# Will this change to a Trainium2 kernel pass its check?

The kernel runs 3 model parts in a row (eva02, sana, gemma270) on the 8 cores of one Trainium2 chip. It is written with Tile and Bass and kept as a source tree under src/, which a build step joins into one file. The check builds it, runs it in the instruction-level simulator with the race detector on, and compares the outputs with a reference. The source before the change passes.

## The change

~~~diff
--- a/src/common/consts.py
+++ b/src/common/consts.py
@@ -29,9 +29,8 @@
         s.dve.wait(s.dve, n)
         for p in (0, 64):
             s.dve.sig(nc.vector.memset(self.first[p:p + 1, :], 1.0))
-        s.uses(self.first)
     def cast(self, s, i):
         s.dve.wait_dma(self.landed[i], 16)
-        s.uses(self.full, self.half, self.small)
+        s.uses(self.full, self.half)
         return s.dve.sig(self.nc.vector.tensor_copy(self.half[:, i], self.full[:, i]))
 
--- a/src/eva02/attention.py
+++ b/src/eva02/attention.py
@@ -17,38 +17,36 @@
     pr.read[6], pr.read[7] = b[0:1], b[1:2]
     pr.scale((K, 0), a)
     pr.scale((Q, 0))
-    pr.part((V, 0), (0, 1), eight)
+    pr.part((K, 1), every, (0, 1, 2, 3, 4))
     pr.turn((K, 0))
     pr.turn((Q, 0))
-    pr.part((V, 0), (2, 3), (0, 1, 2))
+    pr.part((K, 1), every, (5, 6, 7))
     mx.pairs.read = {2: a, 0: pr.read[0] + pr.read[1]}
     for u in ((K, 0), (Q, 0)):
         s.pe.wait(*pr.turned[u])
     mx.unit(0, 0, 2)
-    pr.part((V, 0), (2, 3), (3, 4, 5, 6, 7))
+    pr.scale((K, 1), b)
+    pr.part((Q, 1), every, (0, 1, 2))
     mx.unit(1, 0, 0)
-    pr.part((K, 1), every, (0, 1, 2))
+    pr.part((Q, 1), every, (3, 4))
+    pr.turn((K, 1))
     mx.unit(2, 0, 2)
-    pr.part((K, 1), every, (3, 4, 5))
+    pr.part((Q, 1), every, (5, 6, 7))
+    env.stream.lift("start", s, s.pe, pr.last)
     mx.unit(3, 0, 0)
-    pr.part((K, 1), every, (6, 7))
-    pr.scale((K, 1), b)
-    pr.part((Q, 1), every, (0, 1, 2, 3))
-    pr.turn((K, 1))
-    pr.part((Q, 1), every, (4, 5))
+    pr.part((V, 0), (0, 1), eight)
     s.pe.wait(*pr.turned[K, 1])
     mx.unit(0, 1, 2)
-    pr.part((Q, 1), every, (6, 7))
-    env.stream.lift("start", s, s.pe, pr.last)
+    pr.scale((Q, 1))
+    pr.part((V, 0), (2, 3), eight)
     mx.unit(1, 1, 0)
-    pr.scale((Q, 1))
-    pr.part((V, 1), every, (0, 1, 2))
+    pr.part((V, 1), every, (0, 1))
+    pr.turn((Q, 1))
+    mx.unit(2, 1, 2)
+    pr.part((V, 1), every, (2, 3))
     pr.values(0, 6)
-    mx.unit(2, 1, 2)
-    pr.turn((Q, 1))
-    pr.part((V, 1), every, (3, 4))
     mx.unit(3, 1, 0)
-    pr.part((V, 1), every, (5, 6, 7))
+    pr.part((V, 1), every, (4, 5, 6, 7))
     mx.pairs.read[1] = pr.read[2]
     mx.pairs.read[3] = pr.read[6] + pr.read[7]
 def run(env, s, t):
--- a/src/eva02/layer.py
+++ b/src/eva02/layer.py
@@ -1,4 +1,7 @@
 from src.eva02 import attention, gate, hidden, mlp_in, own_norm
+def load(env, t):
+    with env.lanes.section("e_load") as s:
+        own_norm.load(env, s, t, lambda n: env.ins["eva02_" + n])
 def run(env, t, ex):
     section, g = env.lanes.section, lambda n: env.ins["eva02_" + n]
     with section("e_norm") as s:
--- a/src/eva02/own_norm.py
+++ b/src/eva02/own_norm.py
@@ -5,7 +5,20 @@
 from src.common.warm import spin
 from src.eva02.config import EPS, half
 from src.eva02.tables import expand
-def loads(env, s, t, g):
+def load(env, s, t, g):
+    nc, c = env.nc, env.consts
+    zero = s.pool.sig(nc.gpsimd.memset(t["m_row"][:], 0.0))
+    s.pool.sig(nc.gpsimd.memset(t["parts"][:], 0.0))
+    queues(env, s, t, g)
+    c.start(s)
+    s.pe.wait(s.dve, s.dve.n)
+    spin(nc, s, env.arena, 3, c.ones, t["m_row"][:, 0:512], 1, [(s.pool, zero)])
+    s.pool.wait_dma(env.sem("x3"), 16)
+    s.pool.sig(nc.gpsimd.memset(t["m_row"][0:1, 0:1], 0.0))
+    s.hold(s.pool, s.pool.n, t["parts"])
+    s.hold(s.pool, zero, t["m_row"])
+    s.reads(t["x4"], t["vrow"], t["angles"], t["x_own"], env.rows.tile, c.full, c.half, c.small, c.first)
+def queues(env, s, t, g):
     nc, c = env.nc, env.consts
     x = lambda i: nc.sync.dma_start(out=t["x4"][:, i], in_=g("x")[i * 128:i * 128 + 128, :]).then_inc(env.sem(f"x{i}"), 16)
     def row(at, n, name):
@@ -54,13 +67,8 @@
         return s.dve, s.dve.sig(self.nc.vector.tensor_scalar(out=out, in0=src, scalar1=m["mv"][:, 1:2], scalar2=m["rs"][:, 0:1], op0=ADD, op1=MULT))
 def run(env, s, t, g):
     nc, ar, c, x = env.nc, env.arena, env.consts, t["x4"]
-    loads(env, s, t, g)
-    c.start(s)
-    zero = s.pool.sig(nc.gpsimd.memset(t["m_row"][:], 0.0))
-    s.hold(s.pool, s.pool.sig(nc.gpsimd.memset(t["parts"][:], 0.0)), t["parts"])
     expand(env, s, t)
-    s.pe.wait(s.dve, s.dve.n)
-    warm = lambda n: spin(nc, s, ar, 3, c.ones, t["m_row"][:, 0:512], n, [(s.pool, zero)])
+    warm = lambda n: spin(nc, s, ar, 3, c.ones, t["m_row"][:, 0:512], n, [])
     norms = {i: RowNorm(env, s, f"e_a{i}", EPS) for i in (0, 2, 3)}
     norms[1] = ActNorm(env, s, "e_a1", EPS, x[:, 1], t["junk"][:])
     pe_read, act_read = {}, {}
@@ -94,14 +102,15 @@
     norms[1].finish()
     s.pe.wait(s.dve, c.cast(s, 0))
     chunk(2, 0)
+    columns(env, s, t)
     turn(0)
+    warm(2)
     chunk(2, 1)
     norms[2].finish()
     evacuate(0)
-    columns(env, s, t)
     gains(env, s, t, range(0, 4))
     turn(1)
-    warm(2)
+    warm(1)
     chunk(3, 0, 1)
     evacuate(1)
     norms[3].finish()
@@ -119,7 +128,7 @@
     added()
     c.cast(s, 1)
     nc.scalar.preload_act_table_set("natural_log_exp_and_others")
-    s.uses(t["m_row"], x, t["xh"], t["junk"], t["x_own"], env.rows.tile, t["angles"], t["vrow"])
+    s.uses(t["m_row"], x, t["xh"], t["junk"], t["angles"], t["vrow"])
 def columns(env, s, t):
     nc, ps = env.nc, env.arena.bank(6)[:, 0:16]
     s.pe.wait_dma(env.sem("vrow"), 32)
--- a/src/eva02/project.py
+++ b/src/eva02/project.py
@@ -1,7 +1,7 @@
 from src.common.ops import FN, MULT
 from src.eva02.config import half
 Q, K, V = 0, 1, 2
-BANK = {(K, 0): 0, (Q, 0): 1, (V, 0): 2, (K, 1): 3, (Q, 1): 2, (V, 1): 3}
+BANK = {(K, 0): 0, (Q, 0): 1, (K, 1): 2, (Q, 1): 3, (V, 0): 2, (V, 1): 3}
 TURN = {(K, 0): 6, (Q, 0): 7, (K, 1): 6, (Q, 1): 7}
 class Projections:
     def __init__(self, env, s, t, gained):
--- a/src/schedule.py
+++ b/src/schedule.py
@@ -42,6 +42,7 @@
     env.stream.then("h_mlp", lambda s: cache.load_values(env, s, t, 0))
     env.stream.then("stats", lambda s: cache.load_values(env, s, t, 1))
     y0, y1 = (Gathered(env, f"y{i}", t[n], w, outs[i]) for i, (n, w) in enumerate((("y", 1024), ("y1", 1152))))
+    eva02_layer.load(env, t)
     with exchange.opened(env.tc, t, [y0.rows, y1.rows]) as cc, env.tc.manual_schedule(engines={mybir.EngineType.Pool}):
         ex = exchange.Exchange(env.tc, cc)
         sana_layer.enter_section(env, t, ex, eva02_layer.run(env, t, ex))
~~~

## Review

The diff moves the loads and the constants start of src/eva02/own_norm.py into a new section e_load, adds a spin there, and drops several uses. This look reads the start of own_norm.py before the change: which tiles, queues and semaphores do the loads touch, and what does run order after them?

~~~text
$ cat -n src/eva02/own_norm.py | sed -n '1,75p'
1	import concourse.bass as bass
2	from src.common.linear import accumulate
3	from src.common.norm import RowNorm
4	from src.common.ops import ADD, FN, MULT
5	from src.common.warm import spin
6	from src.eva02.config import EPS, half
7	from src.eva02.tables import expand
8	def loads(env, s, t, g):
9	    nc, c = env.nc, env.consts
10	    x = lambda i: nc.sync.dma_start(out=t["x4"][:, i], in_=g("x")[i * 128:i * 128 + 128, :]).then_inc(env.sem(f"x{i}"), 16)
11	    def row(at, n, name):
12	        nc.scalar.dma_start(out=t["vrow"][:, at:at + n], in_=g(name)[:].unsqueeze(0)).then_inc(env.sem("vrow" + "2" * (at >= 2048)), 16)
13	    c.load(nc.scalar, 0)
14	    row(0, 1024, "g_a")
15	    row(1024, 1024, "b_a")
16	    for i, n in enumerate("qkv"):
17	        row(2048 + 128 * i, 128, f"b_{n}")
18	    nc.scalar.preload_act_table_set("abs_reciprocal_sqrt_and_small")
19	    for i in range(3):
20	        x(i)
21	    env.stream.pump(s, 1)
22	    x(3)
23	    env.stream.pump(s, 2)
24	    pid = nc.sync.partition_id()
25	    for i, n in enumerate(("cos", "sin")):
26	        for part in range(2):
27	            first = pid % 2 * 512 if part == 0 else 512 - pid % 2 * 512
28	            src = g(n)[bass.ds(first, 512), :].rearrange("(t p) c -> p t c", p=128)
29	            nc.sync.dma_start(out=t["angles"][:, i, part * 4:part * 4 + 4], in_=src).then_inc(env.sem(f"angles{i}"), 16)
30	    c.load(nc.sync, 1)
31	    nc.sync.dma_start(out=t["x_own"][:], in_=g("x")[bass.ds(pid // 2 * 128, 128), :]).then_inc(env.sem("x_own"), 16)
32	    env.vec_a.load(s, nc.sync, True)
33	    env.rows.load(nc.sync)
34	    env.vec_b.load(s, nc.sync, False)
35	class ActNorm:
36	    def __init__(self, env, s, site, eps, x, junk):
37	        self.nc, self.s, self.m, self.eps, self.x, self.junk = env.nc, s, env.norms[site], env.consts.eps[eps], x, junk
38	        self.width = x.shape[-1]
39	        s.uses(*self.m.values())
40	    def mean(self):
41	        mv = self.m["mv"]
42	        a = self.s.act.sig(self.nc.scalar.activation(out=self.junk, in_=self.x, func=FN.Identity, accum_out=mv[:, 0:1]))
43	        self.s.act.wait(self.s.act, a)
44	        self.minus = self.s.act.sig(self.nc.scalar.mul(mv[:, 1:2], mv[:, 0:1], -1.0 / self.width))
45	    def finish(self):
46	        nc, s, m = self.nc, self.s, self.m
47	        s.act.wait(s.act, self.minus)
48	        a = s.act.sig(nc.scalar.activation(out=self.junk, in_=self.x, func=FN.Square, bias=m["mv"][:, 1:2], scale=1.0, accum_out=m["st"][:, 0:1]))
49	        s.act.wait(s.act, a)
50	        self.ready = s.act.sig(nc.scalar.activation(out=m["rs"][:], in_=m["st"][:, 0:1], func=FN.Abs_reciprocal_sqrt, bias=self.eps, scale=1.0 / self.width))
51	    def apply(self, out, src):
52	        s, m = self.s, self.m
53	        s.dve.wait(s.act, self.ready)
54	        return s.dve, s.dve.sig(self.nc.vector.tensor_scalar(out=out, in0=src, scalar1=m["mv"][:, 1:2], scalar2=m["rs"][:, 0:1], op0=ADD, op1=MULT))
55	def run(env, s, t, g):
56	    nc, ar, c, x = env.nc, env.arena, env.consts, t["x4"]
57	    loads(env, s, t, g)
58	    c.start(s)
59	    zero = s.pool.sig(nc.gpsimd.memset(t["m_row"][:], 0.0))
60	    s.hold(s.pool, s.pool.sig(nc.gpsimd.memset(t["parts"][:], 0.0)), t["parts"])
61	    expand(env, s, t)
62	    s.pe.wait(s.dve, s.dve.n)
63	    warm = lambda n: spin(nc, s, ar, 3, c.ones, t["m_row"][:, 0:512], n, [(s.pool, zero)])
64	    norms = {i: RowNorm(env, s, f"e_a{i}", EPS) for i in (0, 2, 3)}
65	    norms[1] = ActNorm(env, s, "e_a1", EPS, x[:, 1], t["junk"][:])
66	    pe_read, act_read = {}, {}
67	    def chunk(i, *hs):
68	        s.dve.wait_dma(env.sem(f"x{i}"), 16)
69	        for h in hs:
70	            norms[i].chunk(x[:, i, half(h)])
71	    def turn(i):
72	        xh = t["xh"][:, i % 2]
73	        if i > 1:
74	            s.dve.wait(s.pe, pe_read[i - 2])
75	        s.pe.wait(*norms[i].apply(xh, x[:, i]))
~~~

Lines 55-63 show that run loaded, started the constants, cleared m_row and parts and defined warm inside one section; the queues are sync and scalar. The diff splits this into two sections using s.hold, s.reads and s.uses. Where in src are these section methods and the users of the section defined?

~~~text
$ grep -rnE 'def (section|hold|uses|reads|sig|wait|wait_dma|lift|then|pump|spin|opened|bank|enter_section|manual|start|cast|load)\b' src
src/sana/layer.py:23:def enter_section(env, t, ex, loads):
src/common/rowbias.py:15:    def load(self, queue):
src/common/rowbias.py:19:    def wait(self, s):
src/common/warm.py:1:def spin(nc, s, arena, bank, lhsT, rhs, n, ready):
src/common/arena.py:23:    def bank(self, i):
src/common/stream.py:17:    def then(self, name, load):
src/common/stream.py:19:    def lift(self, name, s, lane, count):
src/common/stream.py:36:    def pump(self, s, upto=None, after=None):
src/common/lanes.py:5:    def sig(self, inst):
src/common/lanes.py:9:    def wait(self, other, n):
src/common/lanes.py:13:    def wait_dma(self, sem, n):
src/common/lanes.py:21:    def hold(self, lane, n, *tensors):
src/common/lanes.py:26:    def uses(self, *tensors):
src/common/lanes.py:28:    def reads(self, *tensors):
src/common/lanes.py:46:    def section(self, name):
src/common/consts.py:21:    def load(self, queue, i):
src/common/consts.py:23:    def start(self, s):
src/common/consts.py:33:    def cast(self, s, i):
src/common/vectors.py:12:    def load(self, s, queue, clear):
src/common/exchange.py:46:def opened(tc, t, rows):
src/build.py:158:def load(name):
~~~

The grep placed the section methods in src/common/lanes.py at lines 5 to 46. This look reads that file: what do uses, reads and hold do for a tile, which semaphores does each section get, and what orders one section after another?

~~~text
$ cat -n src/common/lanes.py | sed -n '1,75p'
1	from contextlib import contextmanager
2	class Lane:
3	    def __init__(self, eng, sem):
4	        self.eng, self.sem, self.n, self.seen = eng, sem, 0, {}
5	    def sig(self, inst):
6	        inst.then_inc(self.sem, 1)
7	        self.n += 1
8	        return self.n
9	    def wait(self, other, n):
10	        if n > self.seen.get(id(other), 0):
11	            self.seen[id(other)] = n
12	            self.eng.wait_ge(other.sem, n)
13	    def wait_dma(self, sem, n):
14	        self.eng.wait_ge(sem, n)
15	class Section:
16	    def __init__(self, nc, sems):
17	        self.pe, self.act, self.dve, self.pool = (
18	            Lane(e, s) for e, s in zip((nc.tensor, nc.scalar, nc.vector, nc.gpsimd), sems)
19	        )
20	        self.done, self.all, self.read, self.late, self.norm_read = {}, [], [], [], {}
21	    def hold(self, lane, n, *tensors):
22	        self.done.setdefault((lane.sem, n), []).extend(t[:] for t in tensors)
23	    def hold_all(self, waits, *tensors):
24	        for w in waits:
25	            self.hold(*w, *tensors)
26	    def uses(self, *tensors):
27	        self.all.extend(tensors)
28	    def reads(self, *tensors):
29	        self.read.extend(tensors)
30	    def close(self):
31	        first = max(self.pe.n - 1, 1)
32	        for tensor, given in self.late:
33	            if not given():
34	                self.hold(self.pe, first, tensor)
35	        self.hold(self.dve, 1, *self.read)
36	        lanes = [x for x in (self.pe, self.act, self.dve, self.pool) if x.n]
37	        for x in lanes:
38	            self.hold(x, x.n, *self.all)
39	        return self.done
40	class Lanes:
41	    def __init__(self, tc):
42	        self.tc = tc
43	        self.sets = [[tc.alloc_semaphore(f"{e}{i}") for e in ("pe", "act", "dve", "pool")] for i in range(2)]
44	        self.turn = 0
45	    @contextmanager
46	    def section(self, name):
47	        s = Section(self.tc.nc, self.sets[self.turn])
48	        self.turn ^= 1
49	        done = {}
50	        with self.tc.tile_critical(name=name, done=done):
51	            yield s
52	            done.update(s.close())
~~~

The same grep placed spin at src/common/warm.py line 1, which the new e_load section of the diff calls on bank 3 with m_row as operand. This look reads that file: which instructions does spin issue, which waits does it place, and does it signal the pe lane or claim the bank or m_row?

~~~text
$ cat -n src/common/warm.py | sed -n '1,20p'
1	def spin(nc, s, arena, bank, lhsT, rhs, n, ready):
2	    for w in ready:
3	        s.pe.wait(*w)
4	    width = rhs.shape[-1]
5	    for _ in range(n):
6	        v = nc.tensor.matmul(arena.bank(bank)[:, 0:width], lhsT, rhs, start=True, stop=True)
7	    return s.pe.sig(v)
~~~

lanes.py lines 40-52 alternate two semaphore sets per section; close adds read tiles at dve 1 and used tiles at the end of each lane that signalled. warm.py issues n matmuls reading the operand, signals only pe, and nothing makes pool wait on pe. The new late pool memset of m_row therefore matters: what do the docs say of how the race detector orders accesses?

~~~text
$ grep -rnE '[Rr]ace.?detect|data race|happens.before|vector.clock' docs
(library or docs, not printed)
~~~

The docs grep pointed to docs/trainium-docs pages that each name a kind of unordered pair which the detector reports: raw-Bass Pool sequences (gpsimd page line 145), an accumulating DMA and a second access to its bytes that nothing orders (DMA page line 529) and two engines on one PSUM bank and quadrant (PSUM page line 206). It did not show its implementation. The diff edits start and cast in src/common/consts.py: what do they wait for, and what may order pe against pool's later memset?

~~~text
$ cat -n src/common/consts.py | sed -n '1,40p'
1	import numpy as np
2	from src.common.ops import BF16, F32
3	def tables():
4	    t = np.zeros((128, 2, 128), np.float32)
5	    t[:, 0, :] = np.eye(128)
6	    for i in range(0, 128, 2):
7	        t[i + 1, 1, i] = -1.0
8	        t[i, 1, i + 1] = 1.0
9	    return t
10	class Consts:
11	    def __init__(self, tc, arena):
12	        self.nc = tc.nc
13	        self.full = arena.place("tables_f", [128, 2, 128], F32, "consts", 0)
14	        self.half = arena.place("tables_b", [128, 3, 128], BF16, "consts", 1024)
15	        self.small = arena.place("small", [128, 8], F32, "consts", 1792)
16	        self.ident, self.rot, self.ones = (self.half[:, i, :] for i in range(3))
17	        self.first = arena.place("first_rows", [128, 128], BF16, "consts", 6528)
18	        self.eps = {1e-6: self.small[:, 0:1], 1e-5: self.small[:, 1:2]}
19	        self.landed = [tc.alloc_semaphore(f"tables{i}") for i in range(2)]
20	        self.tables = self.nc.inline_tensor(tables(), name="tables")
21	    def load(self, queue, i):
22	        queue.dma_start(out=self.full[:, i], in_=self.tables[:, i, :]).then_inc(self.landed[i], 16)
23	    def start(self, s):
24	        nc = self.nc
25	        for v, ap in self.eps.items():
26	            nc.vector.memset(ap, v)
27	        nc.vector.memset(self.half[:, 2, :], 1.0)
28	        n = s.dve.sig(nc.vector.memset(self.first[:], 0.0))
29	        s.dve.wait(s.dve, n)
30	        for p in (0, 64):
31	            s.dve.sig(nc.vector.memset(self.first[p:p + 1, :], 1.0))
32	        s.uses(self.first)
33	    def cast(self, s, i):
34	        s.dve.wait_dma(self.landed[i], 16)
35	        s.uses(self.full, self.half, self.small)
36	        return s.dve.sig(self.nc.vector.tensor_copy(self.half[:, i], self.full[:, i]))
~~~

consts.py lines 23-31 signal dve three times, for the clear of first_rows and then for its two one-rows; no line there makes dve or pool wait on pe. The done map is handed to tile_critical at lanes.py line 50. What do the docs say of done in tile_critical, its entry waits and tiles it leaves out?

~~~text
$ grep -rnE 'done=|tile_critical' docs/trainium-docs/programming-models/02-tile.md
(library or docs, not printed)
~~~

The docs grep pointed to docs/trainium-docs/programming-models/02-tile.md lines 118-160, which say that Tile puts no waits between the instructions of one body and that done gives the semaphore value at which the body is finished with a listed tile. This look reads them: what is kept for tiles left out, and what does the next section wait for at entry?

~~~text
$ cat -n docs/trainium-docs/programming-models/02-tile.md | sed -n '116,168p'
(library or docs, not printed)
~~~

02-tile.md lines 118 and 153-160 showed that Tile puts no waits between the instructions of one body, that with done a body instruction waits for earlier work on its tensors, that later code which depends on what the body does with a listed tile waits for that tile's value, and that Tile retains the drains and warns if done does not list every tensor written in the context or placed through alloc_sbuf_tensor_at, or if the body has a sem_clear or dma_reset. The diff releases m_row at pool zero though a second memset follows. Where in src is m_row allocated, and who else reads or writes it?

~~~text
$ grep -rnE 'm_row|"parts"|spin\(|warm\(' src
src/sana/mlp.py:26:    spin(nc, s, ar, 0, env.consts.ident, t["mixT"][:].rearrange("p a b -> p (a b)")[:, 0:512], 7, [])
src/sana/enter.py:21:    spin(nc, s, ar, 7, env.consts.ident, t["hidT"][:, 0, 0:4, :].rearrange("p a b -> p (a b)"), 6, [])
src/common/warm.py:1:def spin(nc, s, arena, bank, lhsT, rhs, n, ready):
src/common/exchange.py:4:NAMES = ("h0", "h1", "mix", "h_mlp", "stats", "part", "h_s", "states", "h2_s", "part_s", "tokens", "x2", "parts", "y0", "y1", "sent")
src/common/exchange.py:45:    return [t[n][:] for n in ("b", "own", "h2T_par", "stat_par", "part_in", "hT_s_par", "every", "h2T_s_par", "part_s_in", "x_in", "x2_all", "parts")]
src/gemma270/layer.py:30:    ex.to_first("parts", lambda rank: t["parts"][:, rank, :], t["part"][:])
src/gemma270/layer.py:31:    for _ in ex.on_first("parts", t["parts"][:, 1:8, :]):
src/gemma270/mlp.py:55:    p = s.pe.sig(accumulate(nc, s, ar.bank(7)[:, 0:80], [(env.consts.ident, t["parts"][:, r, :] if r else t["part"][:]) for r in range(8)]))
src/gemma270/plan.py:16:           "x_in": ([128, 8, 10], BF16, "land", 15904), "x2_all": ([128, 8, 10], F32, "land", 16064), "parts": ([128, 8, 80], BF16, "land", 16384)}
src/eva02/mixing.py:22:            v = nc.tensor.matmul(self.ar.pairs[pair][:, half(h)], self.c.first[ROWS[h], :], t["m_row"][ROWS[h], c5], start=False, stop=True)
src/eva02/plan.py:39:    "m_row": ([128, 1024], BF16, "cache", 24576),
src/eva02/attention.py:95:    names = ("expand", "a0", "a1", "b", "w_gain", "gain", "bias", "raw", "trig", "turn", "qk", "val", "probs", "m_row", "max_part", "max_neg")
src/eva02/scores.py:38:        n = s.dve.sig(nc.vector.tensor_copy(t["m_row"][0:1, c5], ps[0:1, :]))
src/eva02/scores.py:39:        a = s.act.sig(nc.scalar.copy(t["m_row"][64:65, c5], ps[64:65, :]))
src/eva02/hidden.py:45:    spin(nc, s, ar, 0, env.consts.ident, t["h2T"][:].rearrange("p a b -> p (a b)")[:, 0:512], 8, [])
src/eva02/hidden.py:49:    spin(nc, s, ar, 0, env.consts.ident, t["h2T"][:].rearrange("p a b -> p (a b)")[:, 0:512], 2, [])
src/eva02/own_norm.py:59:    zero = s.pool.sig(nc.gpsimd.memset(t["m_row"][:], 0.0))
src/eva02/own_norm.py:60:    s.hold(s.pool, s.pool.sig(nc.gpsimd.memset(t["parts"][:], 0.0)), t["parts"])
src/eva02/own_norm.py:63:    warm = lambda n: spin(nc, s, ar, 3, c.ones, t["m_row"][:, 0:512], n, [(s.pool, zero)])
src/eva02/own_norm.py:104:    warm(2)
src/eva02/own_norm.py:122:    s.uses(t["m_row"], x, t["xh"], t["junk"], t["x_own"], env.rows.tile, t["angles"], t["vrow"])
src/eva02/mlp_in.py:19:    env.stream.lift("mix", s, s.pe, spin(nc, s, ar, 5, c.ident, t["x_own"][:, 0:512], 11, []))
src/eva02/mlp_in.py:31:    spin(nc, s, ar, 5, env.consts.ident, t["own"][:].rearrange("p a b -> p (a b)")[:, 0:512], 7, [])
~~~

src/eva02/plan.py line 39 gives m_row 128 rows by 1024 columns, so the spin over columns 0:512 covers the cell that the new pool memset writes. Any order could come only through the x3 DMA, issued on sync after stream.pump. This look reads src/common/stream.py: does pump make sync wait on pe or on anything after the spin?

~~~text
$ cat -n src/common/stream.py | sed -n '1,60p'
1	from src.common.arena import BF16, SLOTS, SLOT
2	class Load:
3	    def __init__(self, shape, parts):
4	        self.shape, self.parts = shape, parts
5	class Stream:
6	    def __init__(self, tc, arena):
7	        self.nc, self.arena = tc.nc, arena
8	        self.filled = [tc.alloc_semaphore(f"filled{i}") for i in range(SLOTS)]
9	        self.level = [0] * SLOTS
10	        self.slots = [arena.place(f"slot{i}", [128, SLOT // 2], BF16, "ring", i * SLOT) for i in range(SLOTS)]
11	        self.fences, self.extras = {}, {}
12	        self.loads, self.issued, self.taken, self.credit, self.target = [], 0, 0, {}, {}
13	    def add(self, loads):
14	        self.loads += loads
15	    def fence(self, name):
16	        self.fences[name] = len(self.loads)
17	    def then(self, name, load):
18	        self.extras[name] = load
19	    def lift(self, name, s, lane, count):
20	        del self.fences[name]
21	        self.pump(s, after=(lane, count))
22	        if name in self.extras:
23	            self.extras[name](s)
24	    def slot(self, n):
25	        return self.slots[n % SLOTS]
26	    def view(self, n):
27	        shape = self.loads[n].shape
28	        size = 1
29	        for d in shape:
30	            size *= d
31	        flat = self.slot(n)[:, 0:size]
32	        if len(shape) == 1:
33	            return flat
34	        names = " ".join("abc"[:len(shape)])
35	        return flat.rearrange(f"p ({names}) -> p {names}", **dict(zip("abc", shape)))
36	    def pump(self, s, upto=None, after=None):
37	        if after:
38	            self.nc.sync.wait_ge(after[0].sem, after[1])
39	        while self.issued < min([upto or len(self.loads), len(self.loads), *self.fences.values()]):
40	            n = self.issued
41	            if n >= SLOTS:
42	                if n - SLOTS not in self.credit:
43	                    return
44	                lane, count = self.credit[n - SLOTS]
45	                if lane is not None:
46	                    self.nc.sync.wait_ge(lane.sem, count)
47	            view = self.view(n)
48	            for pick, src in self.loads[n].parts:
49	                self.nc.sync.dma_start(out=pick(view), in_=src).then_inc(self.filled[n % SLOTS], 16)
50	                self.level[n % SLOTS] += 16
51	            self.target[n] = self.level[n % SLOTS]
52	            s.hold(s.pe, max(s.pe.n, 1), self.slot(n))
53	            self.issued += 1
54	    def peek(self, n):
55	        return self.view(n)
56	    def landed(self, n):
57	        return self.filled[n % SLOTS], self.target[n]
58	    def take(self, s):
59	        n = self.taken
60	        self.taken += 1
~~~

stream.py lines 36-53 show sync waiting only for after or for a credit past SLOTS, so no line there makes the x3 DMA follow the spin. The diff also reorders parts in src/eva02/attention.py and moves BANK in src/eva02/project.py. This look reads project.py: do part and turn guard bank reuse in any order?

~~~text
$ cat -n src/eva02/project.py | sed -n '1,75p'
1	from src.common.ops import FN, MULT
2	from src.eva02.config import half
3	Q, K, V = 0, 1, 2
4	BANK = {(K, 0): 0, (Q, 0): 1, (V, 0): 2, (K, 1): 3, (Q, 1): 2, (V, 1): 3}
5	TURN = {(K, 0): 6, (Q, 0): 7, (K, 1): 6, (Q, 1): 7}
6	class Projections:
7	    def __init__(self, env, s, t, gained):
8	        self.env, self.s, self.t, self.gained = env, s, t, gained
9	        self.nc, self.ar, self.c = env.nc, env.arena, env.consts
10	        self.raw, self.scaled, self.rotated, self.turned, self.read = {}, {}, {}, {}, {}
11	        self.w = t["w_gain"]
12	    def part(self, u, tiles, ks):
13	        s, (i, ch) = self.s, u
14	        if tiles[0] == ks[0] == 0:
15	            for w in self.read.get(BANK[u], ()):
16	                s.pe.wait(*w)
17	        if i == V:
18	            s.pe.wait(s.dve, self.gained)
19	        first, end = tiles[0], tiles[-1] + 1
20	        out = self.ar.bank(BANK[u]).rearrange("p (j c) -> p j c", j=4)[:, first:end]
21	        src = self.t["b"][:, first:end] if ch else self.t[f"a{first // 2}"]
22	        for k in ks:
23	            v = self.nc.tensor.matmul(out, self.w[:, i, k, :], src[:, :, k, :], start=first == k == 0, stop=end == 4 and k == 7)
24	        if end == 4 and k == 7:
25	            self._raw(u, v)
26	    def _raw(self, u, last):
27	        nc, s, (i, ch) = self.nc, self.s, u
28	        self.last = s.pe.sig(last)
29	        s.act.wait(s.pe, self.last)
30	        out = self.t["raw"][:, i, half(ch)]
31	        self.raw[u] = s.act.sig(nc.scalar.activation(out=out, in_=self.ar.bank(BANK[u]), func=FN.Identity, bias=self.t["bias"][:, i:i + 1], scale=1.0))
32	        self.read[BANK[u]] = [(s.act, self.raw[u])]
33	    def scale(self, u, ready=()):
34	        nc, s, t, (i, ch), b = self.nc, self.s, self.t, u, len(self.scaled) % 2
35	        for x in ready:
36	            s.dve.wait(*x)
37	        s.dve.wait(s.act, self.raw[u])
38	        if b in self.rotated:
39	            s.dve.wait(s.pe, self.rotated[b])
40	        raw = t["raw"][:, i, half(ch)].unsqueeze(1).to_broadcast([128, 2, 512])
41	        self.scaled[u] = b, s.dve.sig(nc.vector.tensor_tensor(out=t["turn"][:, b], in0=raw, in1=t["trig"][:, :, half(ch)], op=MULT))
42	    def turn(self, u):
43	        nc, s, (i, ch), bank, (b, ready) = self.nc, self.s, u, TURN[u], self.scaled[u]
44	        for w in self.read.get(bank, ()):
45	            s.pe.wait(*w)
46	        s.pe.wait(s.dve, ready)
47	        for j, m in enumerate((self.c.ident, self.c.rot)):
48	            v = nc.tensor.matmul(self.ar.bank(bank), m, self.t["turn"][:, b, j], start=j == 0, stop=j == 1)
49	        self.rotated[b] = s.pe.sig(v)
50	        s.act.wait(s.pe, self.rotated[b])
51	        self.turned[u] = (s.act, s.act.sig(nc.scalar.copy(self.t["qk"][:, i, half(ch)], self.ar.bank(bank))))
52	        self.read[bank] = [self.turned[u]]
53	    def values(self, ch, bank):
54	        nc, s, t = self.nc, self.s, self.t
55	        s.pe.wait(s.act, self.raw[V, ch])
56	        for w in self.read.get(bank, ()):
57	            s.pe.wait(*w)
58	        for j in range(4):
59	            col = ch * 512 + j * 128
60	            v = nc.tensor.transpose(self.ar.bank16(bank)[:, j * 128:j * 128 + 128], t["raw"][:, V, col:col + 128], self.c.ident)
61	        p = s.pe.sig(v)
62	        s.act.wait(s.pe, p)
63	        out = t["val"][:, ch * 4:ch * 4 + 4].rearrange("p a b -> p (a b)")
64	        self.read[bank] = [(s.act, s.act.sig(nc.scalar.copy(out, self.ar.bank16(bank)[:, 0:512])))]
~~~

project.py lines 12-25 show part waiting for bank readers at its first tile and, for V, the gain; turn waits for readers of banks 6 and 7. No wait for tile b stands in part. The diff moves a K chunk 1 part ahead of both turns. This look reads src/eva02/attention.py: what do a and b hold, and does pe wait for b there?

~~~text
$ cat -n src/eva02/attention.py | sed -n '1,58p'
1	from src.eva02.mixing import Mixing
2	from src.eva02.own_norm import value_gains
3	from src.eva02.pairs import Pairs
4	from src.eva02.project import K, Q, V, Projections
5	from src.eva02.scores import Maxima
6	from src.eva02.tables import tables
7	BEHIND = {1: [(4, 1)], 2: [(5, 0)], 3: [(5, 1), (6, 0)], 4: [(6, 1)], 5: [(7, 0)], 6: [(7, 1)]}
8	SCORES = {1: (0, 1), 9: (9, 10), 10: (), 11: (11, 12), 12: (), 13: (13, 14), 14: (), 16: ()}
9	PRODUCTS = {9: (8, 9), 10: (), 11: (10, 11), 12: (), 13: (12, 13), 14: (), 15: (14, 15), 16: ()}
10	def projections(env, s, t, pr, mx):
11	    every, eight = range(4), range(8)
12	    for i in (K, Q):
13	        pr.part((i, 0), (0, 1), eight)
14	    a, b = tables(env, s, t)
15	    for i in (K, Q):
16	        pr.part((i, 0), (2, 3), eight)
17	    pr.read[6], pr.read[7] = b[0:1], b[1:2]
18	    pr.scale((K, 0), a)
19	    pr.scale((Q, 0))
20	    pr.part((V, 0), (0, 1), eight)
21	    pr.turn((K, 0))
22	    pr.turn((Q, 0))
23	    pr.part((V, 0), (2, 3), (0, 1, 2))
24	    mx.pairs.read = {2: a, 0: pr.read[0] + pr.read[1]}
25	    for u in ((K, 0), (Q, 0)):
26	        s.pe.wait(*pr.turned[u])
27	    mx.unit(0, 0, 2)
28	    pr.part((V, 0), (2, 3), (3, 4, 5, 6, 7))
29	    mx.unit(1, 0, 0)
30	    pr.part((K, 1), every, (0, 1, 2))
31	    mx.unit(2, 0, 2)
32	    pr.part((K, 1), every, (3, 4, 5))
33	    mx.unit(3, 0, 0)
34	    pr.part((K, 1), every, (6, 7))
35	    pr.scale((K, 1), b)
36	    pr.part((Q, 1), every, (0, 1, 2, 3))
37	    pr.turn((K, 1))
38	    pr.part((Q, 1), every, (4, 5))
39	    s.pe.wait(*pr.turned[K, 1])
40	    mx.unit(0, 1, 2)
41	    pr.part((Q, 1), every, (6, 7))
42	    env.stream.lift("start", s, s.pe, pr.last)
43	    mx.unit(1, 1, 0)
44	    pr.scale((Q, 1))
45	    pr.part((V, 1), every, (0, 1, 2))
46	    pr.values(0, 6)
47	    mx.unit(2, 1, 2)
48	    pr.turn((Q, 1))
49	    pr.part((V, 1), every, (3, 4))
50	    mx.unit(3, 1, 0)
51	    pr.part((V, 1), every, (5, 6, 7))
52	    mx.pairs.read[1] = pr.read[2]
53	    mx.pairs.read[3] = pr.read[6] + pr.read[7]
54	def run(env, s, t):
55	    pairs = Pairs(s)
56	    pr = Projections(env, s, t, value_gains(env, s, t))
57	    mx, mix = Maxima(env, s, t, pairs), Mixing(env, s, t, pairs)
58	    projections(env, s, t, pr, mx)
~~~

attention.py lines 14-17 take b from tables as readers of banks 6 and 7; they did not show whether pe waits for tile b, so that stays open. In the changed order start is lifted before V chunk 0 reads a0 and a1; that also stays open. The firm finding is the late m_row memset on pool, unordered with the pe spin. Does the check report it?

## Verdict

1. The change splits own_norm.run into e_load and e_norm, drops some uses, adds a pool wait for x3 with a one-cell memset of m_row, and reorders the projections.
2. Before, pool cleared m_row once and signalled zero; every spin in own_norm.py followed that signal (lines 59-63), so pe read m_row after its only write there.
3. Now pe waits for zero and for the dve count reached after c.start, and spin (warm.py lines 4-7) reads m_row columns 0:512 over 128 rows. Pool then waits for x3 alone and writes m_row[0:1, 0:1]. That cell lies in the spin's operand (plan.py line 39). Pool has no wait on pe, and x3 is issued on sync after pump, where pump(s, 1) issues at most the first load and adds no wait on pe (stream.py lines 36-53). Tile adds none between the instructions of one body (02-tile.md line 118). Read and write are unordered: this fires.
4. m_row is also held at zero, before that second write; whether the parts hold or a drain covers e_norm's later spins stays open.
5. first_rows is listed at dve 1 (lanes.py line 35), before its last writes; pe's wait for the dve count after c.start covers pe, other readers are open.
6. Bank reuse: part waits for the bank's readers at its first tile (project.py lines 14-16), which covers K, Q and V on banks 2 and 3.
7. Open: the start lift now precedes V chunk 0's reads of a0 and a1, and the semaphore sets alternate differently. Step 3 weighs most.

Forecast: data race.

## The check

~~~text
tile_stack_eva02_sana_gemma270.py: 48 modules, 2161 lines
E   concourse.bass_interp.WorkerRaceCondition: Worker process crashed during simulation: 1 (exit code 1), 2 (exit code 1), 3 (exit code 1), 4 (exit code 1), 5 (exit code 1), 6 (exit code 1), 7 (exit code 1), 8 (exit code 1)
E   Worker 1 raised bass_rust.RaceCondition: Single-core race (core 0)
E   WRITE(timed_kernel/m_row_180) without proper synchronization with prior op READ(timed_kernel/m_row_180) which is PE instruction #1, but this WRITE is only synchronized with PE instructions through #0.
E   Prior Instruction I-310 :  PE Matmult wait:S[Pool_sequencer_88]>=1 out=[dt.float32@pair1_set+512:[[1024, 128], [1, 512]]] in=[dt.bfloat16@timed_kernel/m_row_180_set:[[1024, 128], [1, 512]], dt.bfloat16@timed_kernel/tables_b_109_set+256:[[384, 128], [1, 128]]] start_tensor_calc=True stop_tensor_calc=True tile_size=(128, 128) tile_position=(0, 0)  update:S[pe0]++1 layer=timed_kernel
E   Current Instruction I-312 :  PL Memset wait:S[x3]>=16 out=[dt.bfloat16@timed_kernel/m_row_180_set:[[1024, 1], [1, 1]]] mode=Const constant=0  update:S[pool0]++1 layer=timed_kernel
E   Prior READ AP: PhysicalAccessPattern(ap=[[1024, 128], [1, 512]], offset=0, dtype=dt.bfloat16, dynamic_ap_info=None, memref='timed_kernel/m_row_180', memsetref='timed_kernel/m_row_180_set', shape_register=None, bass_ap=None)
E   Current WRITE AP: PhysicalAccessPattern(ap=[[1024, 1], [1, 1]], offset=0, dtype=dt.bfloat16, dynamic_ap_info=None, memref='timed_kernel/m_row_180', memsetref='timed_kernel/m_row_180_set', shape_register=None, bass_ap=None)
E   Shadow view of prior READ:17
E   Shadow view of current WRITE:28
E   Prior Instruction Traceback:
E     File "test_sim_stack_eva02_sana_gemma270.py", line 1161, in test_tile_stack_eva02_sana_gemma270
E       _rtest()
E     File "test_sim_stack_eva02_sana_gemma270.py", line 867, in test_tile_stack_eva02_sana_gemma270
E       _ret = tile_stack_eva02_sana_gemma270_kernel(tc, ins, outs)
E     File "src/main.py:17, in tile_stack_eva02_sana_gemma270_kernel
E       schedule__run(common_env__Env(tc, common_arena__Arena(tc.nc, ctx), ins), outs)
E     File "src/schedule.py:45, in schedule__run
E       eva02_layer__load(env, t)
E     File "src/eva02/layer.py:4, in eva02_layer__load
E       eva02_own_norm__load(env, s, t, lambda n: env.ins["eva02_" + n])
E     File "src/eva02/own_norm.py:15, in eva02_own_norm__load
E       common_warm__spin(nc, s, env.arena, 3, c.ones, t["m_row"][:, 0:512], 1, [(s.pool, zero)])
E     File "src/common/warm.py:6, in common_warm__spin
E       v = nc.tensor.matmul(arena.bank(bank)[:, 0:width], lhsT, rhs, start=True, stop=True)
E   Current Instruction Traceback:
E     File "test_sim_stack_eva02_sana_gemma270.py", line 1161, in test_tile_stack_eva02_sana_gemma270
E       _rtest()
E     File "test_sim_stack_eva02_sana_gemma270.py", line 867, in test_tile_stack_eva02_sana_gemma270
E       _ret = tile_stack_eva02_sana_gemma270_kernel(tc, ins, outs)
E     File "src/main.py:17, in tile_stack_eva02_sana_gemma270_kernel
E       schedule__run(common_env__Env(tc, common_arena__Arena(tc.nc, ctx), ins), outs)
E     File "src/schedule.py:45, in schedule__run
E       eva02_layer__load(env, t)
E     File "src/eva02/layer.py:4, in eva02_layer__load
E       eva02_own_norm__load(env, s, t, lambda n: env.ins["eva02_" + n])
E     File "src/eva02/own_norm.py:17, in eva02_own_norm__load
E       s.pool.sig(nc.gpsimd.memset(t["m_row"][0:1, 0:1], 0.0))
E   caused by RuntimeError: in instruction I-312: OpDebugInfo(OpDebugInfoData { op_name: None, tensorizer_id: None, filename: Some("tile_stack_eva02_sana_gemma270.py"), lineno: Some(517), bass_funcname: Some("eva02_own_norm__load"), kernel_name: Some("test_tile_stack_eva02_sana_gemma270:timed_kernel"), 
E   (The other workers' errors are in this exception's `raised`, and on stderr.)
1 failed
~~~

## Finding the cause

The check did report the pair: own_norm.py line 17 on pool against the matmul of warm.py line 6 from own_norm.py line 15. The docs grep had pointed to the gpsimd page near line 145 for two pool instructions in a row. Does src show other pool instructions that wait on pe or on pool itself, and how?

~~~text
$ grep -rnE '\.pool\b|gpsimd' src
src/sana/enter.py:80:    s.pool.wait(s.pe, last[-1])
src/sana/enter.py:81:    s.pool.sig(nc.gpsimd.memset(t["vv"][:, :, :, 32:33], 1.0))
src/sana/enter.py:82:    s.pool.sig(nc.gpsimd.memset(t["bd"][:], 0.0))
src/sana/enter.py:104:    s.hold(s.pool, s.pool.sig(env.nc.gpsimd.memset(t["state"][64:128, 132:165], 0.0)), t["state"])
src/sana/attend.py:17:            s.pool.wait(s.pe, p)
src/common/outputs.py:13:                nc.gpsimd.dma_start(out=self.out[0:128, :], in_=self.tile[:, 0:self.width])
src/common/outputs.py:15:                nc.gpsimd.dma_start(out=self.out[a:a + 128, :], in_=self.rows[a:a + 128, :])
src/common/lanes.py:17:        self.pe, self.act, self.dve, self.pool = (
src/common/lanes.py:18:            Lane(e, s) for e, s in zip((nc.tensor, nc.scalar, nc.vector, nc.gpsimd), sems)
src/common/lanes.py:36:        lanes = [x for x in (self.pe, self.act, self.dve, self.pool) if x.n]
src/common/exchange.py:15:        self.cc.wait_inc(self.sem["sent"], self.tc.nc.gpsimd.remote_dma_broadcast_local_sem_inc, acquire_for_writing=[in_], block_collective=True)
src/gemma270/hand.py:15:    n = s.pool.sig(nc.gpsimd.tensor_scalar(out=one, in0=one, scalar1=1.0, scalar2=None, op0=ADD))
src/gemma270/hand.py:16:    mul = lambda out, a, b, k=1.0: s.pool.sig(nc.gpsimd.tensor_scalar(out=out, in0=a, scalar1=b, scalar2=k, op0=MULT, op1=MULT))
src/gemma270/hand.py:17:    s.pool.wait(s.pool, n)
src/gemma270/hand.py:27:        s.pool.sig(nc.gpsimd.tensor_scalar(out=t["mask"][:, 4 * b:4 * b + 4], in0=col, scalar1=MASK, scalar2=-MASK, op0=MULT, op1=ADD))
src/gemma270/hand.py:28:    n = s.pool.sig(nc.gpsimd.memset(t["k_new"][:], 0.0))
src/eva02/tables.py:5:        s.pool.wait_dma(env.sem(f"angles{i}"), 32)
src/eva02/tables.py:7:        env.expanded.append(s.pool.sig(nc.gpsimd.tensor_copy(out, t["angles"][:, i].unsqueeze(3).to_broadcast([128, 8, 32, 2]))))
src/eva02/tables.py:8:    s.hold(s.pool, env.expanded[1], t["expand"])
src/eva02/own_norm.py:10:    zero = s.pool.sig(nc.gpsimd.memset(t["m_row"][:], 0.0))
src/eva02/own_norm.py:11:    s.pool.sig(nc.gpsimd.memset(t["parts"][:], 0.0))
src/eva02/own_norm.py:15:    spin(nc, s, env.arena, 3, c.ones, t["m_row"][:, 0:512], 1, [(s.pool, zero)])
src/eva02/own_norm.py:16:    s.pool.wait_dma(env.sem("x3"), 16)
src/eva02/own_norm.py:17:    s.pool.sig(nc.gpsimd.memset(t["m_row"][0:1, 0:1], 0.0))
src/eva02/own_norm.py:18:    s.hold(s.pool, s.pool.n, t["parts"])
src/eva02/own_norm.py:19:    s.hold(s.pool, zero, t["m_row"])
~~~

The message ties the fault to the late pool memset in the new section. The docs grep had pointed to line 145 of docs/trainium-docs/engines/04-gpsimd-engine.md on pairs left unwaited on Pool. This look reads around it: must two pool writes of the same bytes in one section be separated by a wait of pool on its own semaphore?

~~~text
$ cat -n docs/trainium-docs/engines/04-gpsimd-engine.md | sed -n '128,150p'
(library or docs, not printed)
~~~

The grep showed waits of pool on pe in sana/enter.py line 80 and on itself in gemma270/hand.py line 17, and the gpsimd page asks, in raw Bass, for a wait on the producer's semaphore where a Pool instruction reads partitions that a different Q7 core wrote in the Pool instruction just before. m_row is held at zero although line 17 writes it later. Which later uses of m_row does run of own_norm.py make?

~~~text
$ cat -n src/eva02/own_norm.py | sed -n '8,87p'
8	def load(env, s, t, g):
9	    nc, c = env.nc, env.consts
10	    zero = s.pool.sig(nc.gpsimd.memset(t["m_row"][:], 0.0))
11	    s.pool.sig(nc.gpsimd.memset(t["parts"][:], 0.0))
12	    queues(env, s, t, g)
13	    c.start(s)
14	    s.pe.wait(s.dve, s.dve.n)
15	    spin(nc, s, env.arena, 3, c.ones, t["m_row"][:, 0:512], 1, [(s.pool, zero)])
16	    s.pool.wait_dma(env.sem("x3"), 16)
17	    s.pool.sig(nc.gpsimd.memset(t["m_row"][0:1, 0:1], 0.0))
18	    s.hold(s.pool, s.pool.n, t["parts"])
19	    s.hold(s.pool, zero, t["m_row"])
20	    s.reads(t["x4"], t["vrow"], t["angles"], t["x_own"], env.rows.tile, c.full, c.half, c.small, c.first)
21	def queues(env, s, t, g):
22	    nc, c = env.nc, env.consts
23	    x = lambda i: nc.sync.dma_start(out=t["x4"][:, i], in_=g("x")[i * 128:i * 128 + 128, :]).then_inc(env.sem(f"x{i}"), 16)
24	    def row(at, n, name):
25	        nc.scalar.dma_start(out=t["vrow"][:, at:at + n], in_=g(name)[:].unsqueeze(0)).then_inc(env.sem("vrow" + "2" * (at >= 2048)), 16)
26	    c.load(nc.scalar, 0)
27	    row(0, 1024, "g_a")
28	    row(1024, 1024, "b_a")
29	    for i, n in enumerate("qkv"):
30	        row(2048 + 128 * i, 128, f"b_{n}")
31	    nc.scalar.preload_act_table_set("abs_reciprocal_sqrt_and_small")
32	    for i in range(3):
33	        x(i)
34	    env.stream.pump(s, 1)
35	    x(3)
36	    env.stream.pump(s, 2)
37	    pid = nc.sync.partition_id()
38	    for i, n in enumerate(("cos", "sin")):
39	        for part in range(2):
40	            first = pid % 2 * 512 if part == 0 else 512 - pid % 2 * 512
41	            src = g(n)[bass.ds(first, 512), :].rearrange("(t p) c -> p t c", p=128)
42	            nc.sync.dma_start(out=t["angles"][:, i, part * 4:part * 4 + 4], in_=src).then_inc(env.sem(f"angles{i}"), 16)
43	    c.load(nc.sync, 1)
44	    nc.sync.dma_start(out=t["x_own"][:], in_=g("x")[bass.ds(pid // 2 * 128, 128), :]).then_inc(env.sem("x_own"), 16)
45	    env.vec_a.load(s, nc.sync, True)
46	    env.rows.load(nc.sync)
47	    env.vec_b.load(s, nc.sync, False)
48	class ActNorm:
49	    def __init__(self, env, s, site, eps, x, junk):
50	        self.nc, self.s, self.m, self.eps, self.x, self.junk = env.nc, s, env.norms[site], env.consts.eps[eps], x, junk
51	        self.width = x.shape[-1]
52	        s.uses(*self.m.values())
53	    def mean(self):
54	        mv = self.m["mv"]
55	        a = self.s.act.sig(self.nc.scalar.activation(out=self.junk, in_=self.x, func=FN.Identity, accum_out=mv[:, 0:1]))
56	        self.s.act.wait(self.s.act, a)
57	        self.minus = self.s.act.sig(self.nc.scalar.mul(mv[:, 1:2], mv[:, 0:1], -1.0 / self.width))
58	    def finish(self):
59	        nc, s, m = self.nc, self.s, self.m
60	        s.act.wait(s.act, self.minus)
61	        a = s.act.sig(nc.scalar.activation(out=self.junk, in_=self.x, func=FN.Square, bias=m["mv"][:, 1:2], scale=1.0, accum_out=m["st"][:, 0:1]))
62	        s.act.wait(s.act, a)
63	        self.ready = s.act.sig(nc.scalar.activation(out=m["rs"][:], in_=m["st"][:, 0:1], func=FN.Abs_reciprocal_sqrt, bias=self.eps, scale=1.0 / self.width))
64	    def apply(self, out, src):
65	        s, m = self.s, self.m
66	        s.dve.wait(s.act, self.ready)
67	        return s.dve, s.dve.sig(self.nc.vector.tensor_scalar(out=out, in0=src, scalar1=m["mv"][:, 1:2], scalar2=m["rs"][:, 0:1], op0=ADD, op1=MULT))
68	def run(env, s, t, g):
69	    nc, ar, c, x = env.nc, env.arena, env.consts, t["x4"]
70	    expand(env, s, t)
71	    warm = lambda n: spin(nc, s, ar, 3, c.ones, t["m_row"][:, 0:512], n, [])
72	    norms = {i: RowNorm(env, s, f"e_a{i}", EPS) for i in (0, 2, 3)}
73	    norms[1] = ActNorm(env, s, "e_a1", EPS, x[:, 1], t["junk"][:])
74	    pe_read, act_read = {}, {}
75	    def chunk(i, *hs):
76	        s.dve.wait_dma(env.sem(f"x{i}"), 16)
77	        for h in hs:
78	            norms[i].chunk(x[:, i, half(h)])
79	    def turn(i):
80	        xh = t["xh"][:, i % 2]
81	        if i > 1:
82	            s.dve.wait(s.pe, pe_read[i - 2])
83	        s.pe.wait(*norms[i].apply(xh, x[:, i]))
84	        tiles = xh.rearrange("t (p k) -> t k p", k=8)
85	        for k in range(8):
86	            if i == 3 and k == 4:
87	                done = s.pe.sig(v)
~~~

Line 71 passes no ready waits to the spins of run; whether a wait on pe in the load section alone would be enough for those reads stays open. A cell of parts instead is held at that last pool value. Who reads parts, waits for x_own and calls fence elsewhere?

~~~text
$ grep -rnE '\["(b|parts|x_own)"\]|"(x_own|rows|start|e_load|e_norm)"|fence\(|ar\.bank\(3\)|SLOTS =' src
src/sana/attend.py:36:    ps = ar.bank(3)[:, 0:297].rearrange("p (j f) -> p j f", f=33)
src/sana/attend.py:40:            v = nc.tensor.matmul(ar.bank(3)[b:b + 64, at:at + n], env.consts.ident[:, a:a + 64], t["every"][:, r, 0:n], start=r == 0, stop=r == 7)
src/schedule.py:20:        (eva[:2], "start"),
src/schedule.py:32:        st.fence(fence)
src/schedule.py:38:    env.stream.then("start", lambda s: spread(env, s, "b_gu", t["b_gu"], [(t["b_gu"][:, i], e(x)) for i, x in enumerate(("b_gate", "b_up"))]))
src/common/arena.py:3:SLOT, SLOTS = 7168, 14
src/common/arena.py:4:SIZES = {"consts": 6784, "rows": 4480, "cache": 34816, "land": 19744, "work": 46272, "ring": SLOTS * SLOT}
src/common/stream.py:15:    def fence(self, name):
src/common/env.py:16:        self.rows = RowBias(tc, arena, "rows", "rows", 0, 2176, [
src/gemma270/layer.py:30:    ex.to_first("parts", lambda rank: t["parts"][:, rank, :], t["part"][:])
src/gemma270/layer.py:31:    for _ in ex.on_first("parts", t["parts"][:, 1:8, :]):
src/gemma270/mlp.py:36:    a = s.act.sig(nc.scalar.activation(out=t["ge"][:].rearrange("p m c -> p (m c)"), in_=ar.bank(3)[:, 0:32], func=FN.Gelu_apprx_tanh))
src/gemma270/mlp.py:55:    p = s.pe.sig(accumulate(nc, s, ar.bank(7)[:, 0:80], [(env.consts.ident, t["parts"][:, r, :] if r else t["part"][:]) for r in range(8)]))
src/gemma270/project.py:58:    sums = ar.bank(3)[:, 0:10].rearrange("p (h b) -> p h b", b=2)
src/eva02/layer.py:3:    with env.lanes.section("e_load") as s:
src/eva02/layer.py:7:    with section("e_norm") as s:
src/eva02/layer.py:9:    ex.to_partner(*((f"h{i}", t["b"][:, 2 * i:2 * i + 2], t[f"a{i}"][:]) for i in range(2)))
src/eva02/project.py:21:        src = self.t["b"][:, first:end] if ch else self.t[f"a{first // 2}"]
src/eva02/plan.py:14:    "x_own": ([128, 1024], BF16, "work", 39936),
src/eva02/attention.py:35:    env.stream.lift("start", s, s.pe, pr.last)
src/eva02/own_norm.py:11:    s.pool.sig(nc.gpsimd.memset(t["parts"][:], 0.0))
src/eva02/own_norm.py:18:    s.hold(s.pool, s.pool.n, t["parts"])
src/eva02/own_norm.py:20:    s.reads(t["x4"], t["vrow"], t["angles"], t["x_own"], env.rows.tile, c.full, c.half, c.small, c.first)
src/eva02/own_norm.py:44:    nc.sync.dma_start(out=t["x_own"][:], in_=g("x")[bass.ds(pid // 2 * 128, 128), :]).then_inc(env.sem("x_own"), 16)
src/eva02/mlp_in.py:10:    s.pe.wait_dma(env.sem("x_own"), 16)
src/eva02/mlp_in.py:18:        nc.tensor.matmul(out, c.ident, t["x_own"][:, cols], start=False, stop=False)
src/eva02/mlp_in.py:19:    env.stream.lift("mix", s, s.pe, spin(nc, s, ar, 5, c.ident, t["x_own"][:, 0:512], 11, []))
src/eva02/mlp_in.py:50:    s.uses(t["own"], t["x_own"], t["xh_m"], t["b_gu"])
~~~

The last look at own_norm.py printed lines 8-87 of the changed file, with vec_a.load, rows.load and vec_b.load inside queues. The first definitions grep placed one load in src/common/vectors.py line 12. This look reads that file: does its clear argument write tiles with pool or dve in the new section, and where are its tiles held?

~~~text
$ cat -n src/common/vectors.py | sed -n '1,40p'
1	from src.common.ops import BF16, F32
2	class Vectors:
3	    def __init__(self, tc, arena, name, at, entries, overlap=False):
4	        self.nc, self.arena, self.entries, self.overlap, self.col, n = tc.nc, arena, entries, overlap, {}, 0
5	        for key, vec in entries:
6	            self.col[key] = n
7	            n += -(-vec.shape[0] // 128)
8	        self.n = n
9	        self.rows = arena.place(name + "_rows", [128, 128], BF16, "consts", at + 512)
10	        self.cols = arena.place(name + "_cols", [128, 128], F32, "consts", at)
11	        self.landed, self.total = tc.alloc_semaphore(name), 0
12	    def load(self, s, queue, clear):
13	        if clear:
14	            queue.wait_ge(s.dve.sem, s.dve.sig(self.nc.vector.memset(self.rows[:], 0.0)))
15	        s.uses(self.rows)
16	        for key, vec in self.entries:
17	            at, full = self.col[key], vec.shape[0] // 128
18	            if full:
19	                queue.dma_start(out=self.rows[at:at + full, :], in_=vec[0:full * 128].rearrange("(k p) -> k p", p=128)).then_inc(self.landed, 16)
20	                self.total += 16
21	            if vec.shape[0] % 128 and self.overlap:
22	                queue.dma_start(out=self.rows[at + full:at + full + 1, :], in_=vec[vec.shape[0] - 128:].unsqueeze(0)).then_inc(self.landed, 16)
23	                self.total += 16
24	            elif vec.shape[0] % 128:
25	                queue.dma_start(out=self.rows[at + full:at + full + 1, 0:vec.shape[0] % 128], in_=vec[full * 128:].unsqueeze(0)).then_inc(self.landed, 16)
26	                self.total += 16
27	    def transpose(self, s, ident, ready, bank, lane=None):
28	        lane = lane or s.dve
29	        s.pe.wait_dma(self.landed, self.total)
30	        s.pe.wait(s.dve, ready)
31	        ps = self.arena.bank16(bank)[:, 0:self.n]
32	        n = s.pe.sig(self.nc.tensor.transpose(ps, self.rows[0:self.n, :], ident[0:self.n, 0:self.n]))
33	        lane.wait(s.pe, n)
34	        self.ready = lane.sig(self.nc.scalar.copy(self.cols[:, 0:self.n], ps) if lane is s.act else self.nc.vector.tensor_copy(self.cols[:, 0:self.n], ps))
35	        s.hold(lane, self.ready, self.rows, self.cols)
36	        return self.ready
37	    def __call__(self, key, k=0):
38	        return self.cols[:, self.col[key] + k:self.col[key] + k + 1]
~~~

The grep showed parts read by gemma270/mlp.py line 55 and named in layer.py lines 30-31, and mlp_in.py line 10 waiting for x_own; the lines around the fence call of schedule.py line 32 stay unread. vectors.py line 15 lists its rows under uses. Does moving the late write to parts, behind its own clear, let the kernel pass?

The message names the pool memset I-312 of m_row, waiting for x3 alone, against the PE matmul I-310 that reads m_row from column 0 on. In own_norm.py, line 10 clears m_row, line 15 lets the spin read its columns 0:512 after zero, and line 17 writes m_row[0:1, 0:1] after x3. Pool waits for x3 and not for pe, so the write can land during the matmul. Line 17 is new in the change and sets it off. m_row is also held at zero by line 19, before that write; whether the spins of line 71 in run, which give no ready waits, are ordered with it stays open. A write of zero to parts, which line 18 holds at that last pool value, has no such reader.

~~~diff
--- a/src/eva02/own_norm.py
+++ b/src/eva02/own_norm.py
@@ -14,7 +14,8 @@
     s.pe.wait(s.dve, s.dve.n)
     spin(nc, s, env.arena, 3, c.ones, t["m_row"][:, 0:512], 1, [(s.pool, zero)])
     s.pool.wait_dma(env.sem("x3"), 16)
-    s.pool.sig(nc.gpsimd.memset(t["m_row"][0:1, 0:1], 0.0))
+    s.pool.wait(s.pool, s.pool.n)
+    s.pool.sig(nc.gpsimd.memset(t["parts"][0:1, 0, 0:1], 0.0))
     s.hold(s.pool, s.pool.n, t["parts"])
     s.hold(s.pool, zero, t["m_row"])
     s.reads(t["x4"], t["vrow"], t["angles"], t["x_own"], env.rows.tile, c.full, c.half, c.small, c.first)
~~~

The race on m_row should be gone, because the clear of line 10 is then its last write in the load section. The kernel likely passes; what could still fail is the reordered projections in attention.py, where the start lift now precedes V chunk 0.

~~~text
tile_stack_eva02_sana_gemma270.py: 48 modules, 2162 lines
Relative error of output 0 in the simulator: 4.937e-03
Relative error of output 1 in the simulator: 4.374e-03
Relative error of output 2 in the simulator: 5.852e-03
1 passed
~~~

## Why

In `src/eva02/own_norm.py`, the new section `e_load` clears `m_row` on pool, and the spin's matmul on pe waits for that signal before it reads columns 0:512. Pool then waits for semaphore `x3`, not for pe, and writes `m_row[0:1, 0:1]`, a cell inside that operand. The check of the changed kernel raised RaceCondition on this pair: memset I-312 against matmul I-310. The patch that moved the write to a cell of `parts`, behind a pool wait on its own count, passed. These runs do not isolate whether that added wait was needed, nor whether the late write would also have raced with the spins in `run`.

In these runs, a clear of `m_row` that the first spin waited for held before the change and in the patched version, while a second write to `m_row`, waiting only for `x3`, raced with that spin's read.

Read before the verdict: src/eva02/own_norm.py:1-75, src/common/lanes.py:1-75, src/common/warm.py:1-20, src/common/consts.py:1-40, docs/trainium-docs/programming-models/02-tile.md:116-168, src/common/stream.py:1-60, src/eva02/project.py:1-75, src/eva02/attention.py:1-58.
